# Will this change to a Trainium2 kernel pass its check?

The kernel runs 3 model parts in a row (vith, minicpm2, bitnet) on the 8 cores of one Trainium2 chip. It is written with Tile and Bass and kept as a source tree under src/, which a build step joins into one file. The check builds it, runs it in the instruction-level simulator with the race detector on, and compares the outputs with a reference. The source before the change passes.

## The change

~~~diff
--- a/src/common/exchange.py
+++ b/src/common/exchange.py
@@ -100,8 +100,6 @@
         start += n
         entry = rehearsal.sends[start - 1][1]
     return [k for k, _, _ in rehearsal.sends]
-def to_owners(out, src):
-    return Move(out, src, rearrange="R (S i) c f -> S (c i) R f")
 def partial(out, src):
     return Move(out, src, rearrange="R (S i) f -> S (R i) f")
 def rows_in_dram(out, src):
--- a/src/common/own.py
+++ b/src/common/own.py
@@ -1,21 +1,8 @@
 from src.common.env import BF16, F32, P
 from src.common.groups import OWN
-from src.common.weave import COLUMN, Pause, pe
+from src.common.weave import pe
 def block(ap, b, width):
     return ap[:, b * width : (b + 1) * width]
-def project_own(env, ring, own_t, w, kn, half, width):
-    out = []
-    for b in range(half // width):
-        ps = env.arena.bank(ring, [P, width])
-        for k in range(kn):
-            for g in range(2):
-                c0 = g * half + b * width
-                env.nc.tensor.matmul(ps[64 * g : 64 * g + 64, :], lhsT=own_t[:, k, :], rhs=w[:, k, c0 : c0 + width], start=k == 0, stop=k == kn - 1)
-            if k % 4 == 3:
-                yield pe(width, 4)
-        out.append(ps)
-        yield Pause(cost=(kn % 4) * width * COLUMN)
-    return out
 def sum_own(env, ring, parts, group, half, width):
     out = []
     for b in range(half // width):
@@ -39,9 +26,4 @@
     return column.unsqueeze(len(shape) - 1).to_broadcast(shape)
 def folds(column):
     return column.rearrange("p (g b) -> p g b", g=2)
-def turn_mix(env, ring, got, kd):
-    ps = env.arena.bank(ring, [P, kd, 64], BF16)
-    for k in range(kd):
-        env.nc.tensor.transpose(ps[:, k, :], got[:, k * P : (k + 1) * P], env.consts.ident[0:64, 0:64])
-    return ps
 
--- /dev/null
+++ b/src/common/partials.py
@@ -0,0 +1,15 @@
+from src.common.env import P
+from src.common.exchange import partial
+from src.common.mm import accumulate, over
+def project(env, name, group, ring, port, side, w, kn, width, block=512):
+    parts = []
+    for c in range(group.n):
+        part = env.arena.tile(f"{name}_part{group.name}", [P, width], slots=group.n)
+        for n0 in range(0, width, block):
+            n1 = min(n0 + block, width)
+            ps = env.arena.bank(ring, [P, n1 - n0])
+            yield from accumulate(env, ps[:], over(kn, lambda j: side(j, c), lambda j: w(j, n0, n1)), n1 - n0)
+            env.copy(part[:, n0:n1], ps[:])
+        parts.append(part)
+    port.send([partial(g[:], p[:]) for g, p in zip(port.tiles, parts)])
+
--- a/src/minicpm2/attn.py
+++ b/src/minicpm2/attn.py
@@ -1,7 +1,7 @@
 from src.common.attend import attend
-from src.common.env import P
-from src.common.own import turn_mix
-from src.minicpm2.config import DH, KD, MY_Q
+from src.common.env import BF16, P
+from src.common.weave import Pause
+from src.minicpm2.config import DH, MY_Q
 PLACES = ((0, 0), (0, 64), (1, 0))
 def mix_of(env, group, rings, qkv):
     nc = env.nc
@@ -18,9 +18,14 @@
             units.append((scores, m + 1, lambda c: v[:, c, :], lambda i=i, h=h: mix[:, i, h * DH : (h + 1) * DH]))
     yield from attend(env, f"m{group.name}", rings, units, DH)
     return mix
-def own_mix(env, ring, got):
-    ps = turn_mix(env, ring, got[:].rearrange("p r f -> p (r f)"), KD)
-    mixT = env.arena.tile("m_mixT", [P, KD, 64], slots=2)
-    env.copy(mixT[:], ps[:])
+def turn_mix(env, group, rings, mix):
+    mixT = env.arena.tile(f"m_mixT{group.name}", [P, 2, group.width])
+    env.nc.vector.memset(mixT[64:128, 1, :], 0.0)
+    for j, n in enumerate((P, DH)):
+        ps = env.arena.bank(rings["t"], [n, group.width], BF16)
+        for c in range(group.n):
+            env.nc.tensor.transpose(ps[:, c * P : (c + 1) * P], mix[:, c, j * P : j * P + n], env.consts.ident[:])
+        env.copy(mixT[0:n, j, :], ps[:])
+    yield Pause(cost=0.1 + 0.1 * group.n, wait=0.5)
     return mixT
 
--- a/src/minicpm2/chain.py
+++ b/src/minicpm2/chain.py
@@ -1,8 +1,9 @@
-from src.common.exchange import Landing, to_owners
+from src.common.exchange import Landing
+from src.common.partials import project
 from src.common.weave import need, wait
 from src.minicpm2 import attn, entry, ffn, oproj, qkv
-from src.minicpm2.config import D, DH, KD, MY_Q
-LAG = {"input": {"A": 8.0, "B": 11.0}, "mix": {"0": 4.5, "1": 8.0}, "gather": {"0": 6.0, "1": 12.0}, "sum": {"0": 7.0, "1": 12.0}}
+from src.minicpm2.config import D, KD, KH
+LAG = {"input": {"A": 8.0, "B": 11.0}, "gather": {"0": 6.0, "1": 12.0}, "sum": {"0": 7.0, "1": 12.0}}
 def inputs(env, s, source, rings):
     y0, own = s.y0[source.name], 16 * source.n
     port = env.ports.open(f"m_in{source.name}", [Landing(f"m_hT{source.name}", [128, 8, KD * own])])
@@ -14,19 +15,21 @@
     env.done(f"qkv{source.name}")
 def rest(env, s, g, rings):
     t, own = s.tiles, 16 * g.n
-    port = env.ports.open(f"m_mix{g.name}", [Landing(f"m_gotmix{g.name}", [64, 8, MY_Q * DH], zero=True, view=lambda ap: ap[g.own, :, :])])
-    mix = yield from attn.mix_of(env, g, rings, s.mqkv)
-    port.send([to_owners(port.tile[g.own, :, :], mix[:])])
-    yield wait(LAG["mix"][g.name])
+    mixT = yield from attn.turn_mix(env, g, rings, (yield from attn.mix_of(env, g, rings, s.mqkv)))
+    yield need("m_wo")
+    got = env.ports.open(f"m_o{g.name}", [Landing(f"m_goto{g.name}{c}", [128, D]) for c in range(g.n)])
+    wo = t["m_wo"]
+    yield from project(env, "m_o", g, rings["mm"], got, lambda j, c: mixT[:, j, c * 128 : (c + 1) * 128], lambda j, n0, n1: wo[:, j, n0:n1], 2, D)
+    yield wait(LAG["sum"][g.name])
     ah = env.ports.open(f"m_h{g.name}", [Landing(f"m_h2T{g.name}", [128, 8, KD * own])])
-    yield need("m_wo")
-    x1 = yield from oproj.project_and_norm(env, g, rings, ah, attn.own_mix(env, rings["t"], port.tile), t["m_wo"], s.mx[int(g.name)], s.cols["m"]["g_m"])
+    x1 = yield from oproj.sum_and_norm(env, g, rings, ah, got.tiles, s.mx[int(g.name)], s.cols["m"]["g_m"])
     env.done(f"m_o{g.name}")
     yield wait(LAG["gather"][g.name])
     yield need("m_wup")
     hid = yield from ffn.hidden(env, g, rings["mm"], ah.tile, t["m_wgate"], t["m_wup"])
     got = env.ports.open(f"m_part{g.name}", [Landing(f"m_got{g.name}{c}", [128, D]) for c in range(g.n)])
-    yield from ffn.down(env, g, rings["mm"], got, hid, t["m_wdown"])
+    wd = t["m_wdown"]
+    yield from project(env, "m_d", g, rings["mm"], got, lambda j, c: hid[:, j, c * 128 : (c + 1) * 128], lambda j, n0, n1: wd[:, j, n0:n1], KH, D)
     env.done(f"m_part{g.name}")
     yield wait(LAG["sum"][g.name])
     s.y1[g.name] = yield from ffn.finish(env, g, rings["mm"], got.tiles, x1)
--- a/src/minicpm2/config.py
+++ b/src/minicpm2/config.py
@@ -11,6 +11,6 @@
 EIGHT = ("core_a", "core_b", "hbm")
 SHARDS = {
     "minicpm2_w_q": (None, EIGHT), "minicpm2_w_k": (None, EIGHT), "minicpm2_w_v": (None, EIGHT),
-    "minicpm2_w_gate": (None, EIGHT), "minicpm2_w_up": (None, EIGHT), "minicpm2_w_down": (EIGHT, None),
+    "minicpm2_w_o": (EIGHT, None), "minicpm2_w_gate": (None, EIGHT), "minicpm2_w_up": (None, EIGHT), "minicpm2_w_down": (EIGHT, None),
 }
 
--- a/src/minicpm2/ffn.py
+++ b/src/minicpm2/ffn.py
@@ -1,8 +1,7 @@
 from src.common.env import ACT, ALU, F32, P
-from src.common.exchange import partial
 from src.common.mm import accumulate, over
 from src.common.own import block, sum_own
-from src.minicpm2.config import BLOCK, D, DEPTH, HALF, HM, KD, KH
+from src.minicpm2.config import BLOCK, DEPTH, HALF, HM, KD, KH
 def hidden(env, group, ring, hT, wgate, wup):
     nc, tile, n = env.nc, env.arena.tile, group.width
     env.act_table("silu")
@@ -19,16 +18,6 @@
         yield from accumulate(env, up[:], over(KD, lambda k: wup[:, k, cols], lambda k: four[:, :, k, :]), n)
         nc.vector.tensor_tensor(group.in_order(hid[:, j, :]), group.gathered(act[:]), group.gathered(up[:]), ALU.mult)
     return hid
-def down(env, group, ring, port, hid, wdown):
-    nc, parts = env.nc, []
-    for c in range(group.n):
-        part = env.arena.tile(f"m_part{group.name}", [P, D], slots=group.n)
-        for n0 in range(0, D, 512):
-            ps = env.arena.bank(ring, [P, 512])
-            yield from accumulate(env, ps[:], over(KH, lambda j: hid[:, j, c * P : (c + 1) * P], lambda j: wdown[:, j, n0 : n0 + 512]), 512)
-            env.copy(part[:, n0 : n0 + 512], ps[:])
-        parts.append(part)
-    port.send([partial(g[:], p[:]) for g, p in zip(port.tiles, parts)])
 def finish(env, group, ring, gots, x1):
     y = env.arena.tile(f"m_y{group.name}", [P, HALF])
     for b, ps in enumerate((yield from sum_own(env, ring, gots, group, HALF, BLOCK))):
--- a/src/minicpm2/loads.py
+++ b/src/minicpm2/loads.py
@@ -6,10 +6,11 @@
     s.add("m_wqkv", [P, KD, 384], lambda t: [
         (t[:, :, c0:c1], ins[f"minicpm2_w_{n}"].rearrange("(k p) n -> p k n", p=P))
         for n, c0, c1 in (("q", 0, 192), ("k", 192, 256), ("k", 256, 320), ("v", 320, 384))])
-    s.add("m_wo", [P, KD, D], lambda t: columns(t, ins["minicpm2_w_o"].rearrange("(k p) n -> p k n", p=P), 12))
+    wo = ins["minicpm2_w_o"]
+    s.add("m_wo", [P, 2, D], lambda t: columns(t[:, 0, :], wo[0:128, :], 3) + columns(t[0:64, 1, :], wo[128:192, :], 3))
     for n in ("gate", "up"):
-        s.add(f"m_w{n}", [P, KD, MY_HID], lambda t, n=n: columns(t, ins[f"minicpm2_w_{n}"].rearrange("(k p) n -> p k n", p=P), 4))
-    s.add("m_wdown", [HM, KH, D], lambda t: columns(t, ins["minicpm2_w_down"].rearrange("(k p) n -> p k n", p=HM), 12))
+        s.add(f"m_w{n}", [P, KD, MY_HID], lambda t, n=n: columns(t, ins[f"minicpm2_w_{n}"].rearrange("(k p) n -> p k n", p=P), 2))
+    s.add("m_wdown", [HM, KH, D], lambda t: columns(t, ins["minicpm2_w_down"].rearrange("(k p) n -> p k n", p=HM), 6))
 def vectors(env, vecs):
     return dict(g_a=vecs.add(env.ins["minicpm2_g_a"][:]), g_m=vecs.add(env.ins["minicpm2_g_m"][:]))
 
--- a/src/minicpm2/oproj.py
+++ b/src/minicpm2/oproj.py
@@ -1,14 +1,14 @@
 from src.common.env import ALU, F32, P
 from src.common.norms import combine, inv_sqrt, square_sum
-from src.common.own import block, folds, project_own, turn_own, turned, wide
+from src.common.own import block, folds, sum_own, turn_own, turned, wide
 from src.common.weave import wait
 from src.minicpm2.config import BLOCK, D, DEPTH, HALF, KD
-def project_and_norm(env, group, rings, port, mixT, wo, x, gain):
+def sum_and_norm(env, group, rings, port, gots, x, gain):
     nc, tile = env.nc, env.arena.tile
     own = 16 * group.n
     x1, h, junk = tile(f"m_r{group.name}", [P, HALF], F32), tile("m_h2", [P, HALF], slots=2), tile("m_junk", [P, HALF], slots=2)
     stats = []
-    for b, ps in enumerate((yield from project_own(env, rings["mm"], mixT, wo, KD, HALF, BLOCK))):
+    for b, ps in enumerate((yield from sum_own(env, rings["mm"], gots, group, HALF, BLOCK))):
         st, xb = env.arena.small(), block(x1, b, BLOCK)
         nc.vector.scalar_tensor_tensor(xb, ps[:], DEPTH, block(x, b, BLOCK), ALU.mult, ALU.add)
         square_sum(env, xb, st[:], block(junk, b, BLOCK))
--- a/src/schedule.py
+++ b/src/schedule.py
@@ -14,7 +14,7 @@
 from src.common.rope import swap_matrix, table, table_load
 from src.common.stream import Stream
 from src.common.vectors import Vectors
-from src.common.weave import need, pe, weave
+from src.common.weave import need, pe, wait, weave
 from src.minicpm2 import chain as m_chain
 from src.minicpm2 import entry as m_entry
 from src.minicpm2 import loads as m_loads
@@ -30,7 +30,7 @@
     "warm": [0, 1],
 }
 X = {"mm": "x.mm", "s": "x.s", "t": "x.t"}
-SHOW = False
+SHOW = True
 SECTIONS = [4, 4, 4, 4, 4, 4]
 Y = {"mm": "y.mm", "s": "y.s", "t": "y.t"}
 def emit(tc, ins, outs):
@@ -65,7 +65,7 @@
     s.vecs[1].load()
     loads(env, s, ["v_rows", "v_wo"])
     table_inputs(env, s)
-    loads(env, s, ["v_wup", "v_wdown", "m_wqkv"])
+    loads(env, s, ["v_wup", "v_wdown"])
     env.ports = Ports(env, SECTIONS, env.arena.rehearsal)
     weave(env, [("loads", bulk(env, s)), ("a", express(env, s)), ("b", back(env, s)), ("out", outputs(env, s)), ("cache", cache(env, s))])
 def table_inputs(env, s):
@@ -79,17 +79,18 @@
     s.mqkv = m_qkv.homes(env)
     yield pe(128, 8)
 def bulk(env, s):
+    yield need("v_qkv")
+    loads(env, s, ["m_wqkv", "m_wo"])
+    env.nc.vector.memset(s.tiles["m_wo"][64:128, 1, :], 0.0)
     yield need("v_attnA")
-    loads(env, s, ["m_wo"])
-    yield need("v_oB")
-    loads(env, s, ["m_wgate", "m_wup", "m_wdown", "b_v"])
+    loads(env, s, ["m_wgate", "m_wup", "m_wdown"])
+    yield need("v_oA")
+    loads(env, s, ["b_v", "b_wqkv"])
     yield need("v_downB")
-    loads(env, s, ["b_wqkv", "b_wo"])
+    loads(env, s, ["b_wo", "b_wgate", "b_wup"])
     yield need("m_part0")
     s.qblk = b_attn.home(env)
     env.done("b_qblk")
-    yield need("m_o1")
-    loads(env, s, ["b_wgate", "b_wup"])
     yield need("b_attn")
     loads(env, s, ["b_wd"])
 def express(env, s):
@@ -122,6 +123,7 @@
     nat = [env.stream.load(f"b_kn{i}") for i in range(4)]
     for i in range(12):
         yield need(f"b_kn{i}")
+        yield wait(6.0)
         yield b_cache.turn(env, "z", s.kT, nat[i], i)
         if i < 8:
             nat.append(env.stream.load(f"b_kn{i + 4}"))
--- a/src/vith/attn.py
+++ b/src/vith/attn.py
@@ -1,7 +1,7 @@
 from src.common.attend import attend
-from src.common.env import ALU, P
-from src.common.own import turn_mix, wide
-from src.vith.config import DH, KD, MY_HEADS
+from src.common.env import ACT, BF16, P
+from src.common.weave import Pause
+from src.vith.config import DH, MY_HEADS
 def mix_of(env, group, rings, qkv):
     qT, kT, v = qkv
     mix = env.arena.tile("v_mix", [P, group.n, MY_HEADS * DH], slots=2)
@@ -13,9 +13,13 @@
             units.append((scores, 4, lambda c, h=h: v[:, c, h * DH : (h + 1) * DH], lambda j=j, h=h: mix[:, j, h * DH : (h + 1) * DH]))
     yield from attend(env, f"v{group.name}", rings, units, DH)
     return mix
-def own_mix(env, ring, got, bv):
-    ps = turn_mix(env, ring, got[:].rearrange("p r f -> p (r f)"), KD)
-    mixT = env.arena.tile("v_mixT", [P, KD, 64], slots=2)
-    env.nc.vector.tensor_tensor(mixT[:], ps[:], wide(bv, [P, KD, 64]), ALU.add)
+def turn_mix(env, group, rings, mix, bv):
+    mixT = env.arena.tile(f"v_mixT{group.name}", [DH, MY_HEADS, group.width])
+    for h in range(MY_HEADS):
+        ps = env.arena.bank(rings["t"], [DH, group.width], BF16)
+        for c in range(group.n):
+            env.nc.tensor.transpose(ps[:, c * P : (c + 1) * P], mix[:, c, h * DH : (h + 1) * DH], env.consts.ident[:])
+        env.nc.scalar.activation(mixT[:, h, :], ps[:], ACT.Identity, bias=bv[0:DH, h : h + 1])
+    yield Pause(cost=0.3, wait=0.5)
     return mixT
 
--- a/src/vith/chain.py
+++ b/src/vith/chain.py
@@ -1,9 +1,10 @@
 from src.common.env import ALU, F32
-from src.common.exchange import Landing, to_owners
-from src.common.weave import Pause, wait
+from src.common.exchange import Landing
+from src.common.partials import project
+from src.common.weave import Pause, need, wait
 from src.vith import attn, ffn, ln_in, oproj, qkv
-from src.vith.config import D, DH, GROUPS, KD, MY_HEADS, SCALE
-LAG = {"mix": {"A": 5.0, "B": 8.0}, "gather": {"A": 8.0, "B": 10.0}, "sum": {"A": 9.0, "B": 11.0}}
+from src.vith.config import D, GROUPS, KD, KH, MY_HEADS, SCALE
+LAG = {"gather": {"A": 8.0, "B": 10.0}, "sum": {"A": 9.0, "B": 11.0}}
 def prologue(env, s):
     t, cols = s.tiles, s.cols["v"]
     out, hTs, hs = qkv.homes(env), [env.arena.tile("v_hT", [128, KD, g.width], slots=2) for g in GROUPS], []
@@ -28,19 +29,22 @@
     env.done("v_qkv")
 def chain(env, s, g, rings):
     t, cols, own = s.tiles, s.cols["v"], 16 * g.n
-    am = env.ports.open(f"v_mix{g.name}", [Landing(f"v_gotmix{g.name}", [64, 8, MY_HEADS * DH], zero=True, view=lambda ap: ap[g.own, :, :])])
     mix = yield from attn.mix_of(env, g, rings, s.vqkv)
-    am.send([to_owners(am.tile[g.own, :, :], mix[:])])
     env.done(f"v_attn{g.name}")
-    yield wait(LAG["mix"][g.name])
+    mixT = yield from attn.turn_mix(env, g, rings, mix, cols["bv"])
+    yield need("v_wo")
+    got = env.ports.open(f"v_o{g.name}", [Landing(f"v_goto{g.name}{c}", [128, D]) for c in range(g.n)])
+    wo = t["v_wo"]
+    yield from project(env, "v_o", g, rings["mm"], got, lambda h, c: mixT[:, h, c * 128 : (c + 1) * 128], lambda h, n0, n1: wo[:, h, n0:n1], MY_HEADS, D)
+    yield wait(LAG["sum"][g.name])
     ah = env.ports.open(f"v_h{g.name}", [Landing(f"v_h2T{g.name}", [128, 8, KD * own])])
-    mixT = attn.own_mix(env, rings["t"], am.tile, cols["bv"])
-    base2 = yield from oproj.project_and_norm(env, g, rings, ah, mixT, t["v_wo"], s.base, t["v_rows"][:, 1, :], cols)
+    base2 = yield from oproj.sum_and_norm(env, g, rings, ah, got.tiles, s.base, t["v_rows"][:, 1, :], cols)
     env.done(f"v_o{g.name}")
     yield wait(LAG["gather"][g.name])
     hid = yield from ffn.up(env, g, rings["mm"], ah.tile, t["v_wup"], cols["bup"])
     got = env.ports.open(f"v_part{g.name}", [Landing(f"v_got{g.name}{c}", [128, D]) for c in range(g.n)])
-    yield from ffn.down(env, g, rings["mm"], got, hid, t["v_wdown"])
+    wd = t["v_wdown"]
+    yield from project(env, "v_d", g, rings["mm"], got, lambda j, c: hid[:, j, c * 128 : (c + 1) * 128], lambda j, n0, n1: wd[:, j, n0:n1], KH, D)
     env.done(f"v_down{g.name}")
     yield wait(LAG["sum"][g.name])
     s.y0[g.name] = yield from ffn.finish(env, g, rings["mm"], got.tiles, base2)
--- a/src/vith/config.py
+++ b/src/vith/config.py
@@ -12,7 +12,7 @@
 SHARDS = {
     "vith_w_q": (None, EIGHT), "vith_b_q": (EIGHT,),
     "vith_w_k": (None, EIGHT), "vith_b_k": (EIGHT,),
-    "vith_w_v": (None, EIGHT),
+    "vith_w_v": (None, EIGHT), "vith_b_v": (EIGHT,), "vith_w_o": (EIGHT, None),
     "vith_w_up": (None, EIGHT), "vith_b_up": (EIGHT,),
     "vith_w_down": (EIGHT, None),
 }
--- a/src/vith/ffn.py
+++ b/src/vith/ffn.py
@@ -1,8 +1,7 @@
 from src.common.env import ACT, ALU, P
-from src.common.exchange import partial
 from src.common.mm import accumulate, over
 from src.common.own import block, sum_own
-from src.vith.config import BLOCK, D, HALF, KD, KH
+from src.vith.config import BLOCK, HALF, KD, KH
 def up(env, group, ring, hT, wup, bup):
     env.act_table("gelu")
     hid, own = env.arena.tile("v_hid", [P, KH, group.width], slots=2), 16 * group.n
@@ -13,16 +12,6 @@
         env.act_table("gelu")
         env.nc.scalar.activation(group.in_order(hid[:, j, :]), group.gathered(ps[:]), ACT.Gelu_apprx_tanh, bias=bup[:, j : j + 1])
     return hid
-def down(env, group, ring, port, hid, wdown):
-    nc, parts = env.nc, []
-    for c in range(group.n):
-        part = env.arena.tile("v_part", [P, D], slots=4)
-        for n0, n1 in ((0, 512), (512, 1024), (1024, 1280)):
-            ps = env.arena.bank(ring, [P, n1 - n0])
-            yield from accumulate(env, ps[:], over(KH, lambda j: hid[:, j, c * P : (c + 1) * P], lambda j: wdown[:, j, n0:n1]), n1 - n0)
-            env.copy(part[:, n0:n1], ps[:])
-        parts.append(part)
-    port.send([partial(g[:], p[:]) for g, p in zip(port.tiles, parts)])
 def finish(env, group, ring, gots, base):
     y = env.arena.tile("v_y0", [P, HALF], slots=2)
     for b, ps in enumerate((yield from sum_own(env, ring, gots, group, HALF, BLOCK))):
--- a/src/vith/loads.py
+++ b/src/vith/loads.py
@@ -1,16 +1,16 @@
 from concourse import bass
 from src.common.env import P
 from src.common.stream import columns
-from src.vith.config import D, DH, HALF, KD, KH
+from src.vith.config import D, DH, HALF, KD, KH, MY_HEADS
 def add(env):
     ins, s = env.ins, env.stream
     for m in range(4):
         s.add(f"v_x{m}", [P, D], lambda t, m=m: [(t[:], ins["vith_x"][m * P : (m + 1) * P, :])], item="v_x", slots=4)
     for n in ("q", "k", "v"):
         s.add(f"v_w{n}", [P, KD, 160], lambda t, n=n: [(t[:], ins[f"vith_w_{n}"].rearrange("(k p) n -> p k n", p=P))])
-    s.add("v_wo", [P, KD, D], lambda t: columns(t, ins["vith_w_o"].rearrange("(k p) n -> p k n", p=P), 10))
-    s.add("v_wup", [P, KD, 640], lambda t: columns(t, ins["vith_w_up"].rearrange("(k p) n -> p k n", p=P), 5))
-    s.add("v_wdown", [P, KH, D], lambda t: columns(t, ins["vith_w_down"].rearrange("(k p) n -> p k n", p=P), 10))
+    s.add("v_wo", [DH, MY_HEADS, D], lambda t: columns(t, ins["vith_w_o"].rearrange("(h p) n -> p h n", p=DH), 5))
+    s.add("v_wup", [P, KD, 640], lambda t: columns(t, ins["vith_w_up"].rearrange("(k p) n -> p k n", p=P), 2))
+    s.add("v_wdown", [P, KH, D], lambda t: columns(t, ins["vith_w_down"].rearrange("(k p) n -> p k n", p=P), 5))
     s.add("v_rows", [P, 2, HALF], lambda t: [
         (t[64 * g : 64 * g + 64, i, :], ins[f"vith_b_{n}"][g * HALF : (g + 1) * HALF].partition_broadcast(64))
         for i, n in enumerate(("o", "down")) for g in range(2)])
@@ -29,6 +29,6 @@
 def vectors(env, vecs):
     ins = env.ins
     g_m, b_m = vecs.add(ins["vith_g_m"][:]), vecs.add(ins["vith_b_m"][:])
-    bv, bup = vecs.add(ins["vith_b_v"][:]), vecs.add(ins["vith_b_up"][:])
+    bv, bup = vecs.add(ins["vith_b_v"][:], DH), vecs.add(ins["vith_b_up"][:])
     return dict(g_m=g_m, b_m=b_m, bv=bv, bup=bup)
 
--- a/src/vith/oproj.py
+++ b/src/vith/oproj.py
@@ -1,18 +1,18 @@
 from src.common.env import ALU, F32, P
 from src.common.norms import combine, ln_scale, square_sum
-from src.common.own import block, folds, project_own, turn_own, turned, wide
+from src.common.own import block, folds, sum_own, turn_own, turned, wide
 from src.common.weave import wait
 from src.vith.config import BLOCK, D, HALF, KD
 def residual(env, x_own, b_o):
     base = env.arena.tile("v_base", [P, HALF], F32)
     env.nc.vector.tensor_tensor(base[:], x_own[:], b_o, ALU.add)
     return base
-def project_and_norm(env, group, rings, port, mixT, wo, base, b_down, cols):
+def sum_and_norm(env, group, rings, port, gots, base, b_down, cols):
     nc, tile = env.nc, env.arena.tile
     own = 16 * group.n
     x1, h, junk = tile("v_x1", [P, HALF], F32, slots=2), tile("v_h2", [P, HALF], slots=2), tile("v_junk", [P, HALF], slots=2)
     stats = []
-    for b, ps in enumerate((yield from project_own(env, rings["mm"], mixT, wo, KD, HALF, BLOCK))):
+    for b, ps in enumerate((yield from sum_own(env, rings["mm"], gots, group, HALF, BLOCK))):
         st, xb = env.arena.small(2), block(x1, b, BLOCK)
         nc.vector.scalar_tensor_tensor(xb, ps[:], 1.0, block(base, b, BLOCK), ALU.mult, ALU.add, accum_out=st[:, 0:1])
         square_sum(env, xb, st[:, 1:2], block(junk, b, BLOCK))
~~~

## Review

The change moves the output projections of vith and minicpm2 from gathered rows to partial sums. Which strands does src/schedule.py run?

~~~text
$ cat -n src/schedule.py | sed -n '1,80p'
1	from types import SimpleNamespace
2	from src.bitnet import attn as b_attn
3	from src.bitnet import cache as b_cache
4	from src.bitnet import chain as b_chain
5	from src.bitnet import entry as b_entry
6	from src.bitnet import loads as b_loads
7	from src.bitnet import rope as b_rope
8	from src.common.arena import Arena
9	from src.common.consts import Consts
10	from src.common.env import Env
11	from src.common.exchange import Ports, plan_sections
12	from src.common.output import gather_rows, store_rows
13	from src.common.rehearsal import Ghost, Rehearsal
14	from src.common.rope import swap_matrix, table, table_load
15	from src.common.stream import Stream
16	from src.common.vectors import Vectors
17	from src.common.weave import need, pe, weave
18	from src.minicpm2 import chain as m_chain
19	from src.minicpm2 import entry as m_entry
20	from src.minicpm2 import loads as m_loads
21	from src.minicpm2 import qkv as m_qkv
22	from src.minicpm2.config import G0, G1
23	from src.vith import chain as v_chain
24	from src.vith import loads as v_loads
25	from src.vith.config import A, B
26	from src.vith.config import HALF as V_HALF
27	BANKS = {
28	    "x.mm": [0, 1], "x.s": [2], "x.t": [3], "y.mm": [4, 5], "y.s": [6], "y.t": [7],
29	    "xy.mm": [0, 1, 4, 5], "xy.s": [2, 6], "xy.t": [3, 7], "z": [6],
30	    "warm": [0, 1],
31	}
32	X = {"mm": "x.mm", "s": "x.s", "t": "x.t"}
33	SHOW = False
34	SECTIONS = [4, 4, 4, 4, 4, 4]
35	Y = {"mm": "y.mm", "s": "y.s", "t": "y.t"}
36	def emit(tc, ins, outs):
37	    ghost, rehearsal = Ghost(), Rehearsal()
38	    program(Env(ghost, ghost, ins, outs, Arena(BANKS, rehearsal), 0))
39	    sends = plan_sections(rehearsal, SECTIONS)
40	    if SHOW:
41	        print("MODEL", [(k, round(t, 1)) for k, (t, _), _ in rehearsal.sends], {k: round(v, 1) for k, v in rehearsal.events.items()})
42	        print("IDLE", round(sum(i[1] for i in rehearsal.idle), 1), [(round(t, 1), round(d, 1), who) for t, d, who in rehearsal.idle if d > 1.5])
43	    with tc.sbuf_pool(name="arena", bufs=1) as sbuf, tc.psum_pool(name="banks", bufs=1) as psum:
44	        pid = tc.nc.gpsimd.partition_id()
45	        with tc.manual_schedule():
46	            program(Env(tc, tc.nc, ins, outs, Arena(BANKS, rehearsal, sbuf, psum, sends), pid))
47	def loads(env, s, names):
48	    for name in names:
49	        s.tiles[name] = env.stream.load(name)
50	def program(env):
51	    s = SimpleNamespace(tiles={}, y0={}, y1={})
52	    env.stream = Stream(env)
53	    v_loads.add(env)
54	    m_loads.add(env)
55	    b_loads.add(env)
56	    env.consts = Consts(env)
57	    s.vecs = (Vectors(env, "early", env.nc.scalar), Vectors(env, "late", env.nc.sync))
58	    s.cols = {"v": v_loads.early_vectors(env, s.vecs[0])}
59	    s.vecs[0].load()
60	    env.consts.more(env)
61	    loads(env, s, ["v_x0", "v_wk", "v_x1", "v_wq", "v_x2", "v_wv", "v_x3"])
62	    s.tiles["v_xown"] = v_loads.own_rows(env)
63	    s.cols["v"].update(v_loads.vectors(env, s.vecs[1]))
64	    s.cols.update(m=m_loads.vectors(env, s.vecs[1]), b=b_loads.vectors(env, s.vecs[1]))
65	    s.vecs[1].load()
66	    loads(env, s, ["v_rows", "v_wo"])
67	    table_inputs(env, s)
68	    loads(env, s, ["v_wup", "v_wdown", "m_wqkv"])
69	    env.ports = Ports(env, SECTIONS, env.arena.rehearsal)
70	    weave(env, [("loads", bulk(env, s)), ("a", express(env, s)), ("b", back(env, s)), ("out", outputs(env, s)), ("cache", cache(env, s))])
71	def table_inputs(env, s):
72	    s.nat = {n: table_load(env, env.ins[f"minicpm2_{n}"], 512, 32) for n in ("cos", "sin")}
73	    s.cs = b_rope.load(env)
74	def tables(env, s):
75	    s.vecs[1].turn()
76	    s.rope = (table(env, "x.t", "m_cos", s.nat["cos"], 512, 32), table(env, "x.t", "m_sin", s.nat["sin"], 512, 32), swap_matrix(env, "swap32", 32))
77	    s.rot = b_rope.rotation(env, s.cs)
78	    s.mx = m_entry.homes(env)
79	    s.mqkv = m_qkv.homes(env)
80	    yield pe(128, 8)
~~~

schedule.py runs five strands. Which needs order the strands in lines 80 to 128?

~~~text
$ cat -n src/schedule.py | sed -n '80,128p'
80	    yield pe(128, 8)
81	def bulk(env, s):
82	    yield need("v_attnA")
83	    loads(env, s, ["m_wo"])
84	    yield need("v_oB")
85	    loads(env, s, ["m_wgate", "m_wup", "m_wdown", "b_v"])
86	    yield need("v_downB")
87	    loads(env, s, ["b_wqkv", "b_wo"])
88	    yield need("m_part0")
89	    s.qblk = b_attn.home(env)
90	    env.done("b_qblk")
91	    yield need("m_o1")
92	    loads(env, s, ["b_wgate", "b_wup"])
93	    yield need("b_attn")
94	    loads(env, s, ["b_wd"])
95	def express(env, s):
96	    yield from v_chain.prologue(env, s)
97	    yield from v_chain.chain(env, s, A, X)
98	    yield from m_chain.inputs(env, s, A, X)
99	    yield from m_chain.rest(env, s, G0, X)
100	    yield from b_chain.chain(env, s, X)
101	def back(env, s):
102	    yield need("v_qkv")
103	    yield from v_chain.chain(env, s, B, Y)
104	    yield from m_chain.inputs(env, s, B, Y)
105	    yield need("qkvA")
106	    yield from m_chain.rest(env, s, G1, Y)
107	def outputs(env, s):
108	    yield need("v_attnA")
109	    yield from tables(env, s)
110	    for event, name, y, g, out, half, again in (
111	        ("b_in", "y10", s.y1, G0, env.outs[1], 768, 1024), ("b_new", "y0A", s.y0, A, env.outs[0], V_HALF, 0),
112	        ("y0B", "y0B", s.y0, B, env.outs[0], V_HALF, 0), ("y11", "y11", s.y1, G1, env.outs[1], 768, 0)):
113	        yield need(event)
114	        rows = yield from gather_rows(env, f"rows_{name}", y[g.name], g, half, again)
115	        if again:
116	            s.x2 = b_entry.residual(env, rows)
117	            env.done("x2")
118	        store_rows(env, rows, out, g, half)
119	def cache(env, s):
120	    yield need("v_oB")
121	    s.kT = b_cache.home(env)
122	    nat = [env.stream.load(f"b_kn{i}") for i in range(4)]
123	    for i in range(12):
124	        yield need(f"b_kn{i}")
125	        yield b_cache.turn(env, "z", s.kT, nat[i], i)
126	        if i < 8:
127	            nat.append(env.stream.load(f"b_kn{i + 4}"))
128	    env.done("b_kT")
~~~

Lines 80 to 128 show bulk, back, outputs and cache gated by need on v_attnA, v_oB, v_qkv, b_kn and others. How does src/common/weave.py resolve need, wait and Pause, and in which order does it resume strands?

~~~text
$ cat -n src/common/weave.py | sed -n '1,47p'
1	from dataclasses import dataclass
2	COLUMN = 0.52e-3
3	FLOOR = 0.06
4	IDLE = 1.5
5	@dataclass
6	class Pause:
7	    cost: float = 0.0
8	    wait: float = 0.0
9	    need: str = None
10	    vec: float = 0.0
11	    heavy: bool = False
12	    bulk: bool = False
13	def pe(columns, count=1, bulk=False):
14	    return Pause(cost=max(columns * COLUMN, FLOOR) * count, bulk=bulk)
15	def wait(us):
16	    return Pause(wait=us)
17	def need(event):
18	    return Pause(need=event)
19	def weave(env, streams):
20	    now, vector = env.now, 0.0
21	    left = {n: [g, now, None, False, False] for n, g in streams}
22	    while left:
23	        starts = {}
24	        for n, one in left.items():
25	            if one[2] in env.events:
26	                one[1], one[2] = max(one[1], env.events[one[2]]), None
27	            if one[2] is None:
28	                starts[n] = max(one[1], vector) if one[3] else one[1]
29	        assert starts, f"streams wait for { {n: one[2] for n, one in left.items()} }"
30	        name = min((n for n in starts if starts[n] <= now), key=lambda n: left[n][4], default=None)
31	        if name is None:
32	            name = min(starts, key=starts.get)
33	            if env.arena.rehearsal:
34	                env.arena.rehearsal.idle.append((now, starts[name] - now, {n: round(starts[n] - now, 1) if n in starts else one[2] for n, one in left.items()}))
35	            if starts[name] - now > IDLE:
36	                env.warm(starts[name] - now)
37	            now = starts[name]
38	        env.tick(now)
39	        try:
40	            p = next(left[name][0])
41	        except StopIteration:
42	            del left[name]
43	            continue
44	        vector = max(vector, now) + p.vec
45	        now += p.cost
46	        left[name][1:] = [now + p.wait, p.need, p.heavy, p.bulk]
47	    return now
~~~

weave.py shows that a strand with an unmet need is skipped, and line 29 asserts when no strand can start; the model clock is deterministic. schedule.py line 75 turns the late vectors in tables, after need v_attnA, while the change reads bv directly after that event. What do add, load and turn do in vectors.py?

~~~text
$ cat -n src/common/vectors.py | sed -n '1,25p'
1	from src.common.env import BF16, F32, P
2	class Vectors:
3	    def __init__(self, env, name, queue):
4	        self.env, self.queue = env, queue
5	        self.rows = env.arena.tile(f"{name}_rows", [P, P])
6	        self.cols = env.arena.tile(f"{name}_cols", [P, P], F32)
7	        self.moves = []
8	        self.used = 0
9	    def add(self, vec, width=P):
10	        n = vec.shape[0] // width
11	        first, self.used = self.used, self.used + n
12	        assert self.used <= P
13	        self.moves.append((self.rows[first : first + n, 0:width], vec.rearrange("(k w) -> k w", w=width)))
14	        return self.cols[:, first : first + n]
15	    def add_at(self, row, col, vec):
16	        self.moves.append((self.rows[row : row + 1, col : col + vec.shape[0]], vec.rearrange("(k w) -> k w", k=1)))
17	    def load(self):
18	        self.env.nc.vector.memset(self.rows[:], 0.0)
19	        for out, src in self.moves:
20	            self.queue.dma_start(out=out, in_=src)
21	    def turn(self):
22	        env, nc = self.env, self.env.nc
23	        ps = env.arena.bank("x.t", [P, P], BF16)
24	        nc.tensor.transpose(ps[:], self.rows[:], env.consts.ident[:])
25	        nc.vector.tensor_copy(self.cols[:], ps[:])
~~~

vectors.py line 25 writes the float columns in turn, and add at line 14 returns only a view of them. A bad read of bv fires if turn_mix for group A runs before that copy. Where in src/ is turn called on the vectors, and where are v_attn events named?

~~~text
$ grep -rnE '\.turn\(|v_attn|vecs\[|\.cols\b' src
src/minicpm2/chain.py:9:    yield from entry.norm_gather(env, source, rings, port, y0, s.cols["m"]["g_a"])
src/minicpm2/chain.py:23:    x1 = yield from oproj.project_and_norm(env, g, rings, ah, attn.own_mix(env, rings["t"], port.tile), t["m_wo"], s.mx[int(g.name)], s.cols["m"]["g_m"])
src/schedule.py:58:    s.cols = {"v": v_loads.early_vectors(env, s.vecs[0])}
src/schedule.py:59:    s.vecs[0].load()
src/schedule.py:63:    s.cols["v"].update(v_loads.vectors(env, s.vecs[1]))
src/schedule.py:64:    s.cols.update(m=m_loads.vectors(env, s.vecs[1]), b=b_loads.vectors(env, s.vecs[1]))
src/schedule.py:65:    s.vecs[1].load()
src/schedule.py:75:    s.vecs[1].turn()
src/schedule.py:82:    yield need("v_attnA")
src/schedule.py:108:    yield need("v_attnA")
src/schedule.py:125:        yield b_cache.turn(env, "z", s.kT, nat[i], i)
src/common/vectors.py:6:        self.cols = env.arena.tile(f"{name}_cols", [P, P], F32)
src/common/vectors.py:14:        return self.cols[:, first : first + n]
src/common/vectors.py:25:        nc.vector.tensor_copy(self.cols[:], ps[:])
src/vith/chain.py:8:    t, cols = s.tiles, s.cols["v"]
src/vith/chain.py:13:            s.vecs[0].turn()
src/vith/chain.py:17:    ln_in.turn(env, hs[0:2], hTs[0], cols["g_a"], cols["b_a"])
src/vith/chain.py:22:    ln_in.turn(env, hs[2:4], hTs[1], cols["g_a"], cols["b_a"])
src/vith/chain.py:30:    t, cols, own = s.tiles, s.cols["v"], 16 * g.n
src/vith/chain.py:34:    env.done(f"v_attn{g.name}")
src/bitnet/chain.py:6:    t, cols, open_ = s.tiles, s.cols["b"], env.ports.open
src/bitnet/chain.py:17:    pr, raw = yield from attn.turn(env, rings, new.tiles, s.rot, s.kT)
src/bitnet/loads.py:30:    return dict(g_a=g_a, g_m=vecs.cols[:, first : first + 3])
~~~

vectors.py writes its columns in turn at line 25. The order of bv against that copy depends on the vith chain and its yields. What does src/vith/chain.py run in the prologue and between v_attn and the first Pause?

~~~text
$ cat -n src/vith/chain.py | sed -n '1,47p'
1	from src.common.env import ALU, F32
2	from src.common.exchange import Landing, to_owners
3	from src.common.weave import Pause, wait
4	from src.vith import attn, ffn, ln_in, oproj, qkv
5	from src.vith.config import D, DH, GROUPS, KD, MY_HEADS, SCALE
6	LAG = {"mix": {"A": 5.0, "B": 8.0}, "gather": {"A": 8.0, "B": 10.0}, "sum": {"A": 9.0, "B": 11.0}}
7	def prologue(env, s):
8	    t, cols = s.tiles, s.cols["v"]
9	    out, hTs, hs = qkv.homes(env), [env.arena.tile("v_hT", [128, KD, g.width], slots=2) for g in GROUPS], []
10	    for m in range(2):
11	        hs.append(ln_in.norm(env, t[f"v_x{m}"]))
12	        if m == 0:
13	            s.vecs[0].turn()
14	            cols["bq_s"] = env.arena.tile("v_bqs", [128, MY_HEADS], F32)
15	            env.nc.vector.tensor_scalar(cols["bq_s"][:], cols["bq"], SCALE, None, ALU.mult)
16	    env.warm(6.0)
17	    ln_in.turn(env, hs[0:2], hTs[0], cols["g_a"], cols["b_a"])
18	    for m in range(2, 4):
19	        hs.append(ln_in.norm(env, t[f"v_x{m}"]))
20	    yield Pause(cost=12.0)
21	    yield from qkv.project_qk(env, GROUPS[0], hTs[0], t["v_wq"], t["v_wk"], cols, out)
22	    ln_in.turn(env, hs[2:4], hTs[1], cols["g_a"], cols["b_a"])
23	    yield from qkv.project_v(env, GROUPS[0], hTs[0], t["v_wv"], out)
24	    yield from qkv.project_qk(env, GROUPS[1], hTs[1], t["v_wq"], t["v_wk"], cols, out)
25	    yield from qkv.project_v(env, GROUPS[1], hTs[1], t["v_wv"], out)
26	    s.base = oproj.residual(env, t["v_xown"], t["v_rows"][:, 0, :])
27	    s.vqkv = out
28	    env.done("v_qkv")
29	def chain(env, s, g, rings):
30	    t, cols, own = s.tiles, s.cols["v"], 16 * g.n
31	    am = env.ports.open(f"v_mix{g.name}", [Landing(f"v_gotmix{g.name}", [64, 8, MY_HEADS * DH], zero=True, view=lambda ap: ap[g.own, :, :])])
32	    mix = yield from attn.mix_of(env, g, rings, s.vqkv)
33	    am.send([to_owners(am.tile[g.own, :, :], mix[:])])
34	    env.done(f"v_attn{g.name}")
35	    yield wait(LAG["mix"][g.name])
36	    ah = env.ports.open(f"v_h{g.name}", [Landing(f"v_h2T{g.name}", [128, 8, KD * own])])
37	    mixT = attn.own_mix(env, rings["t"], am.tile, cols["bv"])
38	    base2 = yield from oproj.project_and_norm(env, g, rings, ah, mixT, t["v_wo"], s.base, t["v_rows"][:, 1, :], cols)
39	    env.done(f"v_o{g.name}")
40	    yield wait(LAG["gather"][g.name])
41	    hid = yield from ffn.up(env, g, rings["mm"], ah.tile, t["v_wup"], cols["bup"])
42	    got = env.ports.open(f"v_part{g.name}", [Landing(f"v_got{g.name}{c}", [128, D]) for c in range(g.n)])
43	    yield from ffn.down(env, g, rings["mm"], got, hid, t["v_wdown"])
44	    env.done(f"v_down{g.name}")
45	    yield wait(LAG["sum"][g.name])
46	    s.y0[g.name] = yield from ffn.finish(env, g, rings["mm"], got.tiles, base2)
47	    env.done(f"y0{g.name}")
~~~

The grep over src/ shows vecs[1].turn at schedule.py line 75 alone, after need v_attnA at line 108; chain.py line 34 marks that event, and the changed turn_mix follows it without a yield. Does done in env.py let another strand run between?

~~~text
$ cat -n src/common/env.py | sed -n '1,47p'
1	from concourse import bass, mybir
2	BF16 = mybir.dt.bfloat16
3	F32 = mybir.dt.float32
4	ACT = mybir.ActivationFunctionType
5	ALU = mybir.AluOpType
6	AXIS = mybir.AxisListType
7	RANKS = 8
8	P = 128
9	COLUMN, WARM = 0.52e-3, 0.3
10	TABLES = {"exp": "natural_log_exp_and_others", "gelu": "gelu_apprx_tanh_and_others", "silu": "silu_and_others"}
11	class Env:
12	    def __init__(self, tc, nc, ins, outs, arena, pid):
13	        self.tc, self.nc = tc, nc
14	        self.ins, self.outs = ins, outs
15	        self.arena, self.pid = arena, pid
16	        self.events, self.now = {}, 0.0
17	        self.consts = self.stream = None
18	        self.turn = 0
19	        self.table = None
20	        self.idle_max = 5.0
21	    def act_table(self, name):
22	        if self.table != name:
23	            self.table = name
24	            self.nc.scalar.preload_act_table_set(TABLES[name])
25	    def copy(self, out, in_, engine=None):
26	        if engine is None:
27	            self.turn += 1
28	            engine = "act" if self.turn % 2 else "dve"
29	        if engine == "act":
30	            return self.nc.scalar.activation(out, in_, ACT.Copy)
31	        return self.nc.vector.tensor_copy(out, in_)
32	    def tick(self, now):
33	        self.now = now
34	        if self.arena.rehearsal:
35	            self.arena.rehearsal.time = now
36	    def warm(self, idle):
37	        if idle > self.idle_max:
38	            idle = self.idle_max
39	        ps = self.arena.bank("warm", [P, 512])
40	        for _ in range(int(idle * WARM / (512 * COLUMN))):
41	            self.nc.tensor.matmul(ps[:], lhsT=self.consts.ident[:], rhs=self.consts.zeros[:], start=True, stop=True)
42	    def done(self, event, at=0.0):
43	        self.events[event] = max(at, self.now)
44	        if self.arena.rehearsal:
45	            self.arena.rehearsal.events[event] = self.events[event]
46	    def my_columns(self, n):
47	        return bass.ds(self.pid * n, n)
~~~

env.py line 42 shows done stores the event and runs no strand. The bv columns are read before turn writes them, as vith/chain.py line 34 and schedule.py lines 75 and 108 show. The class of failure depends on the library. How do lib/concourse and its simulator treat a read of an unwritten tile?

~~~text
$ grep -rnE '[Uu]ninit|[Uu]nwritten|never written|before (it is |being )?writ|not (been )?written|no writer' lib/concourse
(library or docs, not printed)
~~~

bass_interp_rust.pyi lines 453 to 462 show the simulator raising on unwritten reads by default; deadlock against bad read stays open. Do DH and MY_HEADS in src/vith/config.py fit the new bv, v_wo and mixT shapes?

~~~text
$ cat -n src/vith/config.py | sed -n '1,18p'
1	from src.common.groups import Group
2	TOKENS, D, HEADS, DH, HID = 512, 1280, 16, 80, 5120
3	SCALE = 0.111803399
4	KD = D // 128
5	MY_HEADS = HEADS // 8
6	MY_HID = HID // 8
7	KH = MY_HID // 128
8	HALF, BLOCK = D // 2, 320
9	A, B = Group("A", 0, 2), Group("B", 2, 2)
10	GROUPS = (A, B)
11	EIGHT = ("core_a", "core_b", "hbm")
12	SHARDS = {
13	    "vith_w_q": (None, EIGHT), "vith_b_q": (EIGHT,),
14	    "vith_w_k": (None, EIGHT), "vith_b_k": (EIGHT,),
15	    "vith_w_v": (None, EIGHT),
16	    "vith_w_up": (None, EIGHT), "vith_b_up": (EIGHT,),
17	    "vith_w_down": (EIGHT, None),
18	}
~~~

vith/config.py shows DH 80, MY_HEADS 2 and two row blocks per group, so the shapes fit. The open choice is whether the build parks the early bv read or the simulator rejects it. Does the check of the changed kernel stop at that read?

## Verdict

1. The change drops the mix exchange in src/vith/chain.py. The new turn_mix reads bv as an activation bias directly after done("v_attnA"), before any yield.
2. bv is a view of late_cols (vectors.py line 14). The tensor_copy at line 25, inside turn, fills it. The grep over src/ shows vecs[1].turn at schedule.py line 75 alone, in tables, behind need("v_attnA") at line 108.
3. Before, chain.py line 35 yielded a 5.0 wait between done and own_mix, so weave could resume outputs and emit turn. Now env.done (env.py line 42) stores the event, resumes no strand, and turn_mix yields after both activations. The read of bv for group A is therefore emitted before its first write. Tile can order the later write after the read; it cannot supply the data.
4. bass_interp_rust.pyi lines 453 to 462 show unwritten reads raise by default. This weighs most: bad read.
5. Still open: a build refusal; no line read shows a reader parked.
6. Closed: v_wo and mixT shapes fit DH 80 and MY_HEADS 2 (vith/config.py lines 2 and 5).

Forecast: bad read.

## The check

~~~text
tile_stack_vith_minicpm2_bitnet.py: 45 modules, 1524 lines
E   concourse.bass_interp.WorkerFailure: Worker process crashed during simulation: 1 (exit code 1), 2 (exit code 1), 3 (exit code 1), 4 (exit code 1), 5 (exit code 1), 6 (exit code 1), 7 (exit code 1), 8 (exit code 1)
E   Worker 1 raised RuntimeError: Attempt to read data for sbuf tensor late_cols_116 (id: 12) accessed memory that's uninitialized [len(self.mem_ids) = 374]
E   caused by RuntimeError: in instruction I-654: OpDebugInfo(OpDebugInfoData { op_name: None, tensorizer_id: None, filename: Some("tile_stack_vith_minicpm2_bitnet.py"), lineno: Some(1192), bass_funcname: Some("vith_attn__turn_mix"), kernel_name: Some("test_tile_stack_vith_minicpm2_bitnet:timed_kernel"), 
E   (The other workers' errors are in this exception's `raised`, and on stderr.)
1 failed
~~~

## Finding the cause

The run stopped as a bad read: late_cols_116 was uninitialized at I-654, named in vith_attn__turn_mix. The cure likely puts turn ahead of chain A. Which lines of src/ now name vecs, the x.t bank, rings["t"], bv or prologue?

~~~text
$ grep -rnE 'vecs\[|"x\.t"|prologue|rings\["t"\]|bv\b' src
src/minicpm2/attn.py:25:        ps = env.arena.bank(rings["t"], [n, group.width], BF16)
src/minicpm2/qkv.py:21:            pv = env.arena.bank(rings["t"], [P, source.n, DH], BF16)
src/minicpm2/entry.py:30:    rs = inv_sqrt(env, combine(env, rings["t"], [stats[:, 0:1], stats[:, 1:2]])[:], 1.0 / D)
src/minicpm2/entry.py:34:    view = turned(turn_own(env, rings["t"], h, FROM), source)
src/minicpm2/oproj.py:17:    rs = inv_sqrt(env, combine(env, rings["t"], stats)[:], 1.0 / D)
src/minicpm2/oproj.py:21:    view = turned(turn_own(env, rings["t"], h, HALF), group)
src/schedule.py:28:    "x.mm": [0, 1], "x.s": [2], "x.t": [3], "y.mm": [4, 5], "y.s": [6], "y.t": [7],
src/schedule.py:32:X = {"mm": "x.mm", "s": "x.s", "t": "x.t"}
src/schedule.py:58:    s.cols = {"v": v_loads.early_vectors(env, s.vecs[0])}
src/schedule.py:59:    s.vecs[0].load()
src/schedule.py:63:    s.cols["v"].update(v_loads.vectors(env, s.vecs[1]))
src/schedule.py:64:    s.cols.update(m=m_loads.vectors(env, s.vecs[1]), b=b_loads.vectors(env, s.vecs[1]))
src/schedule.py:65:    s.vecs[1].load()
src/schedule.py:75:    s.vecs[1].turn()
src/schedule.py:76:    s.rope = (table(env, "x.t", "m_cos", s.nat["cos"], 512, 32), table(env, "x.t", "m_sin", s.nat["sin"], 512, 32), swap_matrix(env, "swap32", 32))
src/schedule.py:97:    yield from v_chain.prologue(env, s)
src/common/vectors.py:23:        ps = env.arena.bank("x.t", [P, P], BF16)
src/common/attend.py:18:            pT = turn_probs(env, rings["t"], f"{name}_pT", probs, u[1])
src/vith/chain.py:8:def prologue(env, s):
src/vith/chain.py:14:            s.vecs[0].turn()
src/vith/chain.py:34:    mixT = yield from attn.turn_mix(env, g, rings, mix, cols["bv"])
src/vith/attn.py:16:def turn_mix(env, group, rings, mix, bv):
src/vith/attn.py:19:        ps = env.arena.bank(rings["t"], [DH, group.width], BF16)
src/vith/attn.py:22:        env.nc.scalar.activation(mixT[:, h, :], ps[:], ACT.Identity, bias=bv[0:DH, h : h + 1])
src/vith/loads.py:32:    bv, bup = vecs.add(ins["vith_b_v"][:], DH), vecs.add(ins["vith_b_up"][:])
src/vith/loads.py:33:    return dict(g_m=g_m, b_m=b_m, bv=bv, bup=bup)
src/vith/oproj.py:21:    mean, rs = ln_scale(env, combine(env, rings["t"], stats, 2)[:], D)
src/vith/oproj.py:25:    view = turned(turn_own(env, rings["t"], h, HALF), group)
src/bitnet/attn.py:12:    ps = env.arena.bank(rings["t"], [P, 30, MY_B], BF16)
src/bitnet/attn.py:42:        s = bank(rings["s"] if u == 0 else rings["t"], [P, P + 1])
src/bitnet/attn.py:52:        ps = bank(rings["t"], [P, ROWS], BF16)
src/bitnet/ffn.py:24:    pt = env.arena.bank(rings["t"], [HM, KH, TOKENS], BF16)
src/bitnet/entry.py:14:    rs = inv_sqrt(env, combine(env, rings["t"], [stats[:, 0:1], stats[:, 1:2]])[:], 1.0 / D)
src/bitnet/entry.py:18:    pt = turn_own(env, rings["t"], h, HALF)
src/bitnet/oproj.py:18:    pt = env.arena.bank(rings["t"], [P, 3, TOKENS], BF16)
~~~

Which other errors, if any, do the eight workers carry in check.log?

~~~text
$ grep -rnE 'MODEL|raised RuntimeError|Attempt to read|RaceCondition|SemaphoreRace' check.log
35:RuntimeError: Attempt to read data for sbuf tensor late_cols_116 (id: 12) accessed memory that's uninitialized [len(self.mem_ids) = 374]
53:RuntimeError: Attempt to read data for sbuf tensor late_cols_116 (id: 12) accessed memory that's uninitialized [len(self.mem_ids) = 374]
71:RuntimeError: Attempt to read data for sbuf tensor late_cols_116 (id: 12) accessed memory that's uninitialized [len(self.mem_ids) = 374]
89:RuntimeError: Attempt to read data for sbuf tensor late_cols_116 (id: 12) accessed memory that's uninitialized [len(self.mem_ids) = 374]
107:RuntimeError: Attempt to read data for sbuf tensor late_cols_116 (id: 12) accessed memory that's uninitialized [len(self.mem_ids) = 374]
125:RuntimeError: Attempt to read data for sbuf tensor late_cols_116 (id: 12) accessed memory that's uninitialized [len(self.mem_ids) = 374]
143:RuntimeError: Attempt to read data for sbuf tensor late_cols_116 (id: 12) accessed memory that's uninitialized [len(self.mem_ids) = 374]
161:RuntimeError: Attempt to read data for sbuf tensor late_cols_116 (id: 12) accessed memory that's uninitialized [len(self.mem_ids) = 374]
176:E   Worker 1 raised RuntimeError: Attempt to read data for sbuf tensor late_cols_116 (id: 12) accessed memory that's uninitialized [len(self.mem_ids) = 374]
~~~

check.log printed the same late_cols_116 error for each listed worker; the printed lines name no race. The grep shows bv read at vith/attn.py line 22 and turn called at schedule.py line 75. Does turning the late vectors between prologue and chain A make the kernel pass?

Worker 1 reads uninitialized memory of late_cols_116 at I-654 in vith_attn__turn_mix. src/vith/attn.py line 22 takes bv as the activation bias, and bv is a view of late_cols, which vectors.py line 25 writes inside turn. Vectors.turn for the late vectors is called at schedule.py line 75, in tables, and the strand outputs reaches it after need("v_attnA"). The change removed the wait of 5.0 that followed done("v_attnA") in src/vith/chain.py and calls turn_mix at line 34 of that file, which reads bv, with no yield between done and that activation. The strand outputs cannot resume in between, so the activation is emitted ahead of the copy that fills its bias, and no earlier writer exists for it to wait on.

~~~diff
--- a/src/schedule.py
+++ b/src/schedule.py
@@ -72,7 +72,6 @@
     s.nat = {n: table_load(env, env.ins[f"minicpm2_{n}"], 512, 32) for n in ("cos", "sin")}
     s.cs = b_rope.load(env)
 def tables(env, s):
-    s.vecs[1].turn()
     s.rope = (table(env, "x.t", "m_cos", s.nat["cos"], 512, 32), table(env, "x.t", "m_sin", s.nat["sin"], 512, 32), swap_matrix(env, "swap32", 32))
     s.rot = b_rope.rotation(env, s.cs)
     s.mx = m_entry.homes(env)
@@ -95,6 +94,7 @@
     loads(env, s, ["b_wd"])
 def express(env, s):
     yield from v_chain.prologue(env, s)
+    s.vecs[1].turn()
     yield from v_chain.chain(env, s, A, X)
     yield from m_chain.inputs(env, s, A, X)
     yield from m_chain.rest(env, s, G0, X)
~~~

The transpose and copy into late_cols come before both vith chains in program order, so the bv activation waits for the copy and the uninitialized read should be gone. The kernel likely passes; a fault further on, hidden until now by this stop, remains possible.

~~~text
tile_stack_vith_minicpm2_bitnet.py: 45 modules, 1524 lines
Relative error of output 0 in the simulator: 3.750e-03
Relative error of output 1 in the simulator: 4.217e-03
Relative error of output 2 in the simulator: 7.161e-03
1 passed
~~~

The fix was run again with one part left out at a time (lines of the changed kernel):
- src/schedule.py:75: not needed, the check passes without it.
- src/schedule.py:98: needed, the last part left.

What is left of the fix, which passes:

~~~diff
--- a/src/schedule.py
+++ b/src/schedule.py
@@ -95,6 +95,7 @@
     loads(env, s, ["b_wd"])
 def express(env, s):
     yield from v_chain.prologue(env, s)
+    s.vecs[1].turn()
     yield from v_chain.chain(env, s, A, X)
     yield from m_chain.inputs(env, s, A, X)
     yield from m_chain.rest(env, s, G0, X)
~~~

## Why

In src/vith/chain.py the changed chain marks v_attnA done and calls turn_mix with no yield between. In turn_mix, line 22 of src/vith/attn.py reads bv, a view of late_cols, as the activation bias. The copy in Vectors.turn fills late_cols, and the strand outputs called it for the late vectors behind need("v_attnA"), so group A's activation was emitted first. The run stopped in vith_attn__turn_mix on uninitialized memory of late_cols_116. With turn also called right after the prologue the check passed, and removing the later call in tables proved unnecessary. In these runs, the read of bv failed when it was first emitted in the same strand step that released the strand filling late_cols, and held when a call of turn for the late vectors was emitted before it.

Read before the verdict: src/schedule.py:1-80, src/schedule.py:80-128, src/common/weave.py:1-47, src/common/vectors.py:1-25, src/vith/chain.py:1-47, src/common/env.py:1-47, src/vith/config.py:1-18.
